# Will this change to a Trainium2 kernel pass its check?

The kernel runs 3 model parts in a row (amd135, samvit, qwen05) on the 8 cores of one Trainium2 chip. It is written with Tile and Bass and kept as a source tree under src/, which a build step joins into one file. The check builds it, runs it in the instruction-level simulator with the race detector on, and compares the outputs with a reference. The source before the change passes.

## The change

~~~diff
--- a/src/amd135/ffn.py
+++ b/src/amd135/ffn.py
@@ -1,9 +1,12 @@
-from src.amd135.config import CHUNKS, EPS, GROUPS
+from src.amd135.config import CHUNKS, EPS, FH, GROUPS
 from src.common import ffn, norm
-from src.common.activate import Gated
+from src.common.env import P
 from src.common.ffn import OTHER, OWN
 from src.common.hidden import Hidden
-ORDER = ((OWN, 0), (OTHER, 0), (OTHER, 1), (OWN, 1))
+from src.common.matmul import HALF
+BLOCKS = FH // P
+PER = HALF // P
+ORDER = [(OWN, b) for b in range(4)] + [(OTHER, b) for b in range(BLOCKS)] + [(OWN, b) for b in range(4, BLOCKS)]
 def run(env, l, talk, xb, window, meanwhile):
     a, pre = env.arena, f"a{l}."
     hT, st = [a[f"{pre}h{i}T"] for i in range(2)], [a[f"{pre}fst{i}"] for i in range(2)]
@@ -18,11 +21,10 @@
     meanwhile()
     env.stream.hold(hT[OTHER][:, 0, :])
     env.stream.open(window)
-    weights = lambda g: [env.stream.get(f"{pre}w_{n}{g}") for n in ("gate", "up")]
-    two = lambda n: [a[f"{pre}{n}{i}"] for i in range(2)]
-    Hidden(env, pre[:-1], ORDER, weights, Gated(env, two("silu"), two("hid"), st), hT, hidT, ((2, 3), (0, 1)), (4, 5)).run()
+    weights = lambda b: [(env.stream.get(f"{pre}w_{n}{b // PER}"), slice(b % PER * P, (b % PER + 1) * P)) for n in ("gate", "up")]
+    Hidden(env, pre[:-1], ORDER, weights, hT, hidT, st).run()
     env.stream.free(*(f"{pre}w_{n}{g}" for g in range(GROUPS) for n in ("gate", "up")))
     down = [env.stream.get(f"{pre}w_down{g}") for g in range(GROUPS)]
-    ffn.finish(env, talk, pre[:-1], xb, hidT, down, (6, 2), last=True)
+    ffn.finish(env, talk, pre[:-1], xb, hidT, st, down, (4, 2), last=True)
     env.stream.free(*(f"{pre}w_down{g}" for g in range(GROUPS)))
 
--- a/src/amd135/plan.py
+++ b/src/amd135/plan.py
@@ -39,8 +39,8 @@
             *(b(f"h{i}T", (P, CHUNKS, P), BF16, (ffn, qkv)[i], ffn) for i in range(2)),
             *(b(f"fst{i}", (P, 16), F32, (ffn, qkv)[i], ffn) for i in range(2)),
             *(b(f"hid{i}T", (P, FH // P, P), BF16, ffn) for i in range(2)),
-            *(b(f"silu{i}", (P, 512), BF16, ffn) for i in range(2)),
-            *(b(f"hid{i}", (P, 512), BF16, ffn) for i in range(2)),
+            *(b(f"bent{i}", (P, P), BF16, ffn) for i in range(2)),
+            *(b(f"{n}{i}", (P, P), F32, ffn) for n in ("gate", "diag", "wide") for i in range(2)),
             b("there", (P, D), F32, ffn),
             b("back", (P, D), F32, qkv, f"a{l + 1}.qkv" if l + 1 < LAYERS else "s.qkv"),
         ]
--- a/src/common/activate.py
+++ b/src/common/activate.py
@@ -1,39 +1,3 @@
-from src.common.env import ACT, ALU
-from src.common.matmul import HALF
 def ready(env, function):
     env.act.activation(env.arena["c.tiny"][:], env.consts.ones[:, :1], function)
-class Gated:
-    def __init__(self, env, silu, hid, scales):
-        self.env, self.silu, self.hid, self.scales = env, silu, hid, scales
-        self.read, self.tiles = [], [*silu, *hid, *scales]
-    def step(self, flow, k, who, g, ps, marks, hid_free):
-        silu, hid, scale = self.silu[k % 2], self.hid[k % 2], self.scales[who][:, 1:2]
-        if k >= 2:
-            flow.wait("act", self.read[k - 2][1])
-        flow.wait("act", marks[0])
-        acted = ("act", flow.mark("act", self.env.act.activation(silu[:], ps[0][:], ACT.Silu, scale=scale)))
-        if hid_free:
-            flow.wait("dve", hid_free)
-        flow.wait("dve", marks[1], acted)
-        mul = self.env.dve.scalar_tensor_tensor(out=hid[:], in0=ps[1][:], scalar=scale, in1=silu[:], op0=ALU.mult, op1=ALU.mult)
-        done = ("dve", flow.mark("dve", mul))
-        self.read.append((acted, done))
-        return done
-class Gelu:
-    def __init__(self, env, pre, hid, bias):
-        self.env, self.pre, self.hid, self.bias = env, pre, hid, bias
-        self.read, self.tiles = [], [*pre, *hid, bias]
-        self.acted = []
-    def step(self, flow, k, who, g, ps, marks, hid_free):
-        pre, hid = self.pre[k % 2], self.hid[k % 2]
-        if k >= 2:
-            flow.wait("dve", self.acted[k - 2])
-        flow.wait("dve", marks[0])
-        add = self.env.dve.tensor_tensor(out=pre[:], in0=ps[0][:], in1=self.bias[:, g * HALF : (g + 1) * HALF], op=ALU.add)
-        self.read.append((("dve", flow.mark("dve", add)),))
-        if hid_free:
-            flow.wait("act", hid_free)
-        flow.wait("act", self.read[k][0])
-        self.acted.append(("act", flow.mark("act", self.env.act.activation(hid[:], pre[:], ACT.Gelu_apprx_tanh))))
-        return self.acted[k]
 
--- a/src/common/ffn.py
+++ b/src/common/ffn.py
@@ -1,18 +1,20 @@
+from src.common.env import ACT, ALU
 from src.common.matmul import project_banks
-from src.common.order import copy_on
 from src.common.routes import WHOLE
 OWN, OTHER = 0, 1
 def share(talk, name, mine, theirs, last=False):
     talk.send(name, lambda r: [(r ^ 1, theirs, mine)], WHOLE, last=last)
     talk.wait(name, WHOLE, [theirs])
-def finish(env, talk, pre, xb, hidT, weights, banks, last):
-    a = env.arena
+def finish(env, talk, pre, xb, hidT, scales, weights, banks, last):
+    a, scale = env.arena, [s[:, 1:2] for s in scales]
     there, back = a[f"{pre}.there"], a[f"{pre}.back"]
     for engine, (cols, ps) in zip(("act", "dve"), project_banks(env, f"{pre}.ps_down", banks[OTHER], hidT[OTHER], weights)):
-        copy_on(env, engine, there[:, cols], ps[:])
+        if engine == "act":
+            env.act.activation(there[:, cols], ps[:], ACT.Copy, scale=scale[OTHER])
+        else:
+            env.dve.tensor_scalar(out=there[:, cols], in0=ps[:], scalar1=scale[OTHER], scalar2=None, op0=ALU.mult)
     share(talk, "y", there[:], back[:], last)
-    out = project_banks(env, f"{pre}.ps_down", banks[OWN], hidT[OWN], weights)
-    for cols, ps in out:
-        env.residual.add(ps[:], cols)
+    for cols, ps in project_banks(env, f"{pre}.ps_down", banks[OWN], hidT[OWN], weights):
+        env.residual.add(ps[:], cols, scale[OWN])
     env.residual.rounded([(slice(None), back)], xb, env.pool)
 
--- a/src/common/hidden.py
+++ b/src/common/hidden.py
@@ -1,59 +1,63 @@
-from src.common.env import BF16, F32, P
-from src.common.matmul import HALF, accumulate
-from src.common.order import alternate
-BLOCKS = HALF // P
+from src.common.env import ACT, ALU, F32, P
+from src.common.ffn import OTHER, OWN
+from src.common.matmul import accumulate
+BANKS = (0, 1, 2, 3, 6)
+LAG = 3
+SPREAD = {3: OWN, 6: OTHER}
 class Hidden:
-    def __init__(self, env, pre, order, weights, activate, hT, hidT, banks, folds):
-        self.env, self.flow, self.order, self.weights, self.activate = env, env.flow, order, weights, activate
-        self.hT, self.hidT = hT, hidT
-        a, n = env.arena, len(weights(0))
-        self.ps = [[a.banks(f"{pre}.psU", b, [P, HALF], F32) for b in pair] for pair in banks]
-        self.psH = [a.banks(f"{pre}.psH", b, [P, BLOCKS, P], BF16) for b in folds]
-        assert all(len(p) == n for p in self.ps)
-        self.products, self.ready, self.folded, self.left = [], [], [], []
+    def __init__(self, env, pre, order, weights, hT, hidT, scales):
+        self.env, self.flow, self.order, self.weights = env, env.flow, order, weights
+        self.hT, self.hidT, self.scales = hT, hidT, scales
+        two = lambda n: [env.arena[f"{pre}.{n}{i}"] for i in range(2)]
+        self.gate, self.bent, self.diag, self.wide = two("gate"), two("bent"), two("diag"), two("wide")
+        self.ps = [env.arena.banks(f"{pre}.psU", b, [P, 2, P], F32) for b in BANKS]
+        self.psS = env.arena.banks(f"{pre}.psS", 7, [P, P], F32)
+        self.products, self.acted, self.done, self.spread = [], [], [], {}
     def run(self):
-        env, tiles = self.env, {}
-        ws = [w for _, g in self.order for w in self.weights(g)]
-        flat = [t for pair in self.ps for t in pair]
+        env, flow, tiles, n = self.env, self.flow, {}, len(self.order)
+        ws = list({id(w): w for _, b in self.order for w, _ in self.weights(b)}.values())
         with env.tc.tile_critical(name="hidden", done=tiles):
-            self.flow.begin()
-            for k in range(len(self.order)):
-                self._step(k)
-            self._fold(len(self.order) - 1)
-            inner = self.activate.tiles
-            shared = [*self.hidT, *self.psH]
-            tiles.update(self.flow.done({"pe": [*self.hT, *ws, *flat, *shared, *inner, env.consts.ident], "act": [*flat, *shared, *inner], "dve": [*flat, *shared, *inner]}))
-    def _step(self, k):
-        who, g = self.order[k]
-        marks = []
-        for i, w in enumerate(self.weights(g)):
-            ps = self.ps[k % 2][i]
-            if k >= 2:
-                self.flow.wait("pe", self.activate.read[k - 2][i])
-            last = accumulate(self.env, ps[:], [(self.hT[who][:, c, :], w[:, c, :]) for c in range(w.shape[1])], last=True)
-            marks.append(("pe", self.flow.mark("pe", last)))
-            if i == 0 and k:
-                self._fold(k - 1)
-        self.products.append(marks)
-        hid_free = self.folded[k - 2] if k >= 2 else None
-        self.ready.append(self.activate.step(self.flow, k, who, g, self.ps[k % 2], marks, hid_free))
-        if k:
-            self._leave(k - 1)
-    def _fold(self, k):
-        if k >= 2:
-            self.flow.wait("pe", self.left[k - 2])
-        self.flow.wait("pe", self.ready[k])
-        hid, ps = self.activate.hid[k % 2], self.psH[k % 2]
-        for b in range(BLOCKS):
-            last = self.env.pe.transpose(ps[:, b, :], hid[:, b * P : (b + 1) * P], self.env.consts.ident[:])
-        self.folded.append(("pe", self.flow.mark("pe", last)))
-        if k == len(self.order) - 1:
-            self._leave(k)
-    def _leave(self, k):
-        who, g = self.order[k]
-        engine = alternate(k, "act", "dve")
-        self.flow.wait(engine, self.folded[k])
-        out = self.hidT[who][:, g * BLOCKS : (g + 1) * BLOCKS, :]
-        copy = self.env.act.copy if engine == "act" else self.env.dve.tensor_copy
-        self.left.append((engine, self.flow.mark(engine, copy(out, self.psH[k % 2][:]))))
+            flow.begin()
+            for k in range(n + LAG + 1):
+                if k < n:
+                    self._product(k)
+                if k in SPREAD:
+                    self._spread(SPREAD[k])
+                if 0 <= k - LAG < n:
+                    self._bend(k - LAG)
+                if k > LAG:
+                    self._multiply(k - LAG - 1)
+            inner = [*self.gate, *self.bent, *self.diag, *self.wide, *self.ps, self.psS]
+            pe, dve = [*self.hT, *ws, env.consts.ones, *inner], [env.consts.ident, *self.scales, self.hidT[OWN], *inner]
+            tiles.update(flow.done({"pe": pe, "act": inner, "dve": dve}))
+            last = max(k for k, (who, _) in enumerate(self.order) if who == OTHER)
+            tiles[flow.sems["dve"], self.done[last][1]] = [self.hidT[OTHER][:]]
+    def _product(self, k):
+        who, b = self.order[k]
+        ps = self.ps[k % len(BANKS)]
+        if k >= len(BANKS):
+            self.flow.wait("pe", self.done[k - len(BANKS)])
+        for i, (w, cols) in enumerate(self.weights(b)):
+            last = accumulate(self.env, ps[:, i, :], [(w[:, c, cols], self.hT[who][:, c, :]) for c in range(w.shape[1])], last=True)
+        self.products.append(("pe", self.flow.mark("pe", last)))
+    def _spread(self, who):
+        env, flow, diag = self.env, self.flow, self.diag[who]
+        scale = self.scales[who][:, 1:2]
+        made = flow.mark("dve", env.dve.tensor_scalar(out=diag[:], in0=env.consts.ident[:], scalar1=scale, scalar2=None, op0=ALU.mult))
+        flow.wait("pe", ("dve", made), *self.spread.values())
+        put = flow.mark("pe", env.pe.matmul(self.psS[:], env.consts.ones[:], diag[:], start=True, stop=True))
+        flow.wait("act", ("pe", put))
+        self.spread[who] = ("act", flow.mark("act", env.act.copy(self.wide[who][:], self.psS[:])))
+    def _bend(self, k):
+        flow, who, gate, bent = self.flow, self.order[k][0], self.gate[k % 2], self.bent[k % 2]
+        flow.wait("dve", self.products[k], self.spread[who], *self.acted[max(k - 2, 0) : max(k - 1, 0)])
+        mul = self.env.dve.tensor_tensor(out=gate[:], in0=self.ps[k % len(BANKS)][:, 0, :], in1=self.wide[who][:], op=ALU.mult)
+        scaled = ("dve", flow.mark("dve", mul))
+        flow.wait("act", scaled, *self.done[max(k - 2, 0) : max(k - 1, 0)])
+        self.acted.append(("act", flow.mark("act", self.env.act.activation(bent[:], gate[:], ACT.Silu))))
+    def _multiply(self, k):
+        flow, (who, b) = self.flow, self.order[k]
+        flow.wait("dve", self.acted[k])
+        mul = self.env.dve.tensor_tensor(out=self.hidT[who][:, b, :], in0=self.ps[k % len(BANKS)][:, 1, :], in1=self.bent[k % 2][:], op=ALU.mult)
+        self.done.append(("dve", flow.mark("dve", mul)))
 
--- a/src/common/residual.py
+++ b/src/common/residual.py
@@ -2,8 +2,9 @@
 class Residual:
     def __init__(self, env, x):
         self.env, self.x, self.due = env, x, None
-    def add(self, term, cols=slice(None)):
-        self.env.dve.tensor_tensor(out=self.x[:, cols], in0=term, in1=self.x[:, cols], op=ALU.add)
+    def add(self, term, cols=slice(None), scale=1.0):
+        x = self.x[:, cols]
+        self.env.dve.scalar_tensor_tensor(out=x, in0=term, scalar=scale, in1=x, op0=ALU.mult, op1=ALU.add)
     def rounded(self, terms, xb, engine):
         x = self.x
         for cols, t in terms:
~~~

## Review

The change rewrites src/common/hidden.py and drops Gated and Gelu from src/common/activate.py. Where is flow defined, with its begin, wait, mark and done?

~~~text
$ grep -rnE 'class Flow|def (begin|wait|mark|done|accumulate|project_banks|banks|hold|open|get|free|ready)\(|Flow\(' src
src/schedule.py:44:    env.flow = Flow(env, "flow")
src/common/arena.py:54:    def banks(self, name, first, shape, dtype):
src/common/flow.py:1:class Flow:
src/common/flow.py:7:    def begin(self):
src/common/flow.py:10:    def mark(self, engine, ins):
src/common/flow.py:14:    def wait(self, engine, *marks):
src/common/flow.py:22:    def done(self, tiles):
src/common/stream.py:42:    def hold(self, arrival):
src/common/stream.py:46:    def open(self, loads, gate=None, thin=False):
src/common/stream.py:77:    def get(self, name):
src/common/stream.py:80:    def free(self, *names):
src/common/activate.py:3:def ready(env, function):
src/common/matmul.py:3:def accumulate(env, out, pairs, last=False):
src/common/matmul.py:12:def project_banks(env, name, bank, hT, weights):
src/common/exchange.py:51:    def wait(self, name, n, acquire):
src/common/exchange.py:57:    def open(self, outs, names):
src/amd135/qkv.py:78:    def free(self):
~~~

What do the untouched lines of src/amd135/ffn.py do with hT, st and the banks before Hidden is built?

~~~text
$ cat -n src/amd135/ffn.py | sed -n '1,40p'
1	from src.amd135.config import CHUNKS, EPS, GROUPS
2	from src.common import ffn, norm
3	from src.common.activate import Gated
4	from src.common.ffn import OTHER, OWN
5	from src.common.hidden import Hidden
6	ORDER = ((OWN, 0), (OTHER, 0), (OTHER, 1), (OWN, 1))
7	def run(env, l, talk, xb, window, meanwhile):
8	    a, pre = env.arena, f"a{l}."
9	    hT, st = [a[f"{pre}h{i}T"] for i in range(2)], [a[f"{pre}fst{i}"] for i in range(2)]
10	    hidT = [a[f"{pre}hid{i}T"] for i in range(2)]
11	    xm = a[pre + "xm"]
12	    norm.rms_squares(env, xm, a[pre + "junk"], st[OWN])
13	    norm.rms_features(env, pre + "psT", xm, hT[OWN], lambda c: env.columns["am"].col("g_m", l * CHUNKS + c), (4, 5))
14	    ffn.share(talk, "hT", hT[OWN][:], hT[OTHER][:])
15	    norm.rms_scale(env, st[OWN], EPS)
16	    ffn.share(talk, "st", st[OWN][:, 0:2], st[OTHER][:, 0:2])
17	    env.residual.settle()
18	    meanwhile()
19	    env.stream.hold(hT[OTHER][:, 0, :])
20	    env.stream.open(window)
21	    weights = lambda g: [env.stream.get(f"{pre}w_{n}{g}") for n in ("gate", "up")]
22	    two = lambda n: [a[f"{pre}{n}{i}"] for i in range(2)]
23	    Hidden(env, pre[:-1], ORDER, weights, Gated(env, two("silu"), two("hid"), st), hT, hidT, ((2, 3), (0, 1)), (4, 5)).run()
24	    env.stream.free(*(f"{pre}w_{n}{g}" for g in range(GROUPS) for n in ("gate", "up")))
25	    down = [env.stream.get(f"{pre}w_down{g}") for g in range(GROUPS)]
26	    ffn.finish(env, talk, pre[:-1], xb, hidT, down, (6, 2), last=True)
27	    env.stream.free(*(f"{pre}w_down{g}" for g in range(GROUPS)))
~~~

Lines 12 to 18 of src/amd135/ffn.py run norm.rms_squares, rms_features on banks (4, 5), two shares, settle and meanwhile before Hidden; flow is built at src/schedule.py line 44 from src/common/flow.py. What do begin, mark, wait and done do with the semaphores there?

~~~text
$ cat -n src/common/flow.py | sed -n '1,50p'
1	class Flow:
2	    def __init__(self, env, name):
3	        self.env = env
4	        self.engines = {"pe": env.pe, "act": env.act, "dve": env.dve}
5	        self.sems = {n: env.tc.alloc_semaphore(f"{name}_{n}") for n in self.engines}
6	        self.begin()
7	    def begin(self):
8	        self.count = dict.fromkeys(self.engines, 0)
9	        self.seen = {n: dict.fromkeys(self.engines, 0) for n in self.engines}
10	    def mark(self, engine, ins):
11	        ins.then_inc(self.sems[engine], 1)
12	        self.count[engine] += 1
13	        return self.count[engine]
14	    def wait(self, engine, *marks):
15	        for other, count in marks:
16	            if other != engine and count > self.seen[engine][other]:
17	                self.engines[engine].wait_ge(self.sems[other], count)
18	                self.seen[engine][other] = count
19	    def follow(self, engine, ins):
20	        count = self.mark(engine, ins)
21	        self.engines[engine].wait_ge(self.sems[engine], count)
22	    def done(self, tiles):
23	        return {(self.sems[e], self.count[e]): [t[:] for t in ts] for e, ts in tiles.items()}
~~~

Flow.wait skips waits on the same engine and begin sets the Python counts to zero without an instruction; done maps (semaphore, count) to tiles. What accumulation flags and bank count do accumulate and project_banks use in src/common/matmul.py?

~~~text
$ cat -n src/common/matmul.py | sed -n '1,40p'
1	from src.common.env import F32, P
2	HALF = 512
3	def accumulate(env, out, pairs, last=False):
4	    pairs = list(pairs)
5	    return [env.pe.matmul(out, l, r, start=i == 0, stop=i == len(pairs) - 1) for i, (l, r) in enumerate(pairs)][-1 if last else 0]
6	def column_groups(width):
7	    return [(c, min(c + HALF, width)) for c in range(0, width, HALF)]
8	def project(env, ps, hT, weights):
9	    chunks = [(w, k) for w in weights for k in range(w.shape[1])]
10	    cols = column_groups(weights[0].shape[2])
11	    return [accumulate(env, ps[:, lo:hi], [(hT[:, c, :], w[:, k, lo:hi]) for c, (w, k) in enumerate(chunks)]) for lo, hi in cols][0]
12	def project_banks(env, name, bank, hT, weights):
13	    out = []
14	    for k, (lo, hi) in enumerate(column_groups(weights[0].shape[2])):
15	        ps = env.arena.banks(name, bank + k, [P, hi - lo], F32)
16	        project(env, ps, hT, [w[:, :, lo:hi] for w in weights])
17	        out.append((slice(lo, hi), ps))
18	    return out
~~~

The change gives the dve semaphore two counts in the done map, one for hidT[OTHER] and one for the tiles of the dve list. What does docs/ say on tile_critical, done and on reuse of semaphores?

~~~text
$ grep -rnE 'tile_critical|critical section|done=|then_inc|semaphore.*(clear|reset|reuse)' docs
(library or docs, not printed)
~~~

The grep points to docs/trainium-docs/programming-models/02-tile.md lines 118 to 141. What does the page say on the tiles of a done map and on several counts of one semaphore?

~~~text
$ cat -n docs/trainium-docs/programming-models/02-tile.md | sed -n '112,175p'
(library or docs, not printed)
~~~

The page says that Tile puts no waits between one body instruction and another; with done=, it still holds a body instruction behind previous work on its operands, and holds later dependents of a listed tile for the value given. That one semaphore may carry two counts is likely. How does src/common/exchange.py order a received st, hT or back tile before its readers?

~~~text
$ cat -n src/common/exchange.py | sed -n '1,75p'
1	from contextlib import contextmanager
2	from concourse import bass
3	from src.common.env import CORES
4	from src.common.routes import PAIR, arms, engines
5	GROUP = [list(range(CORES))]
6	PORT = 4
7	TARGETS = 4
8	def transfers(rank, to, lanes, dst, src, end):
9	    out, rows = [], src.shape[0] // len(lanes)
10	    assert rows % PORT == 0, (src.shape, lanes)
11	    for i, e in enumerate(lanes):
12	        pieces = []
13	        for k in range(rows // PORT):
14	            first = rows * i + PORT * ((k + rank + to) % (rows // PORT))
15	            group = slice(first, first + PORT)
16	            pieces.append(([bass.Src(src[group])], [end(dst[group])]))
17	        out.append(bass.RemoteDMATransfer(dma_engine_mask=1 << e, pieces=pieces))
18	    return out
19	class Talk:
20	    def __init__(self, env, cc, names):
21	        self.env, self.cc = env, cc
22	        self.arrive = dict(zip(names, cc.sems))
23	        self.local, self.spread = cc.sems[len(names) :]
24	        self.sent = []
25	    def send(self, name, moves, width=PAIR, last=False):
26	        self.sent.append((moves, abs(width)))
27	        for rank, places in arms(self.env):
28	            out = [self._transfers(name, rank, to, places[to], width, dst, src) for to, dst, src in moves(rank)]
29	            for k in range(0, len(out), TARGETS):
30	                self.cc.remote_dma_fused([t for ts in out[k : k + TARGETS] for t in ts], local_sem=self.local)
31	            if last:
32	                self._wait_for_reads(rank)
33	    def arrive_at_root(self, waits, last=False):
34	        for rank, _ in arms(self.env):
35	            if last:
36	                self._wait_for_reads(rank)
37	            for name, count, acquire in waits if rank == 0 else []:
38	                self.wait(name, count, acquire)
39	    def _wait_for_reads(self, rank):
40	        done = [(width, src) for moves, width in self.sent for _, _, src in moves(rank)]
41	        if done:
42	            self.cc.wait_inc(self.local, sum(w for w, _ in done), acquire_for_writing=[s for _, s in done], block_collective=True)
43	    def _transfers(self, name, rank, to, at, width, dst, src):
44	        end = lambda ap: bass.Dst(ap, rid=at.rid, pnc=at.pnc, write_sem=self.arrive[name].sem)
45	        return transfers(rank, to, engines(rank, to, width), dst, src, end)
46	    def gather(self, name, dst, src, pattern):
47	        cc = self.cc
48	        n = cc.remote_dma_broadcast_einops(dst, src, remote_sem=self.arrive[name], repeat=pattern, local_sem=self.spread)
49	        cc.wait_inc(self.spread, self.env.pool.remote_dma_broadcast_local_sem_inc, acquire_for_writing=[src], block_collective=True)
50	        self.wait(name, n, [dst])
51	    def wait(self, name, n, acquire):
52	        self.cc.wait_inc(self.arrive[name], n, acquire=acquire)
53	class Exchange:
54	    def __init__(self, env):
55	        self.env = env
56	    @contextmanager
57	    def open(self, outs, names):
58	        args = dict(replica_groups=GROUP, sems=len(names) + 2, shared_outs=[o[:] for o in outs], alternate_barrier_sems=True)
59	        with self.env.tc.collective(**args) as cc:
60	            yield Talk(self.env, cc, names)
~~~

exchange.py line 42 acquires sent sources, st[OWN] among them, for writing at the last share, and the new finish reads scale[OWN] after it. What does acquire_for_writing do to later reads, by the library?

~~~text
$ grep -rnE acquire_for_writing lib/concourse/tile.py
(library or docs, not printed)
~~~

The grep shows acquire_for_writing in lib/concourse/tile.py, among others in lines 733 to 801. Does wait_inc treat the source as written, so that a later DVE read of st[OWN] waits for it or counts as a bad read?

~~~text
$ cat -n lib/concourse/tile.py | sed -n '728,807p'
(library or docs, not printed)
~~~

By the wait_inc docstring in tile.py, naming a source in acquire_for_writing holds this core's later writes of that source, not its reads, so finish may read scale[OWN]. Two groups of matmuls share one psU bank in the new _product, at [:, 0, :] and [:, 1, :], each with start set, and the change calls act.activation with ACT.Copy and a tile as scale. What do the docs state on activation with Copy and on PSUM groups in one bank?

~~~text
$ grep -rnE '\bCopy\b|has_written|pending.zero' docs/trainium-docs/engines
(library or docs, not printed)
~~~

The docs lines show that on TRN2 start clears the has_written bits of the 2 KiB bank, in the 32-partition quadrants written, but not the data, so the finished gate half stays readable. The Copy rule is still open. Which lines in the docs show activation with a scale given per partition, or scalar.mul with a tile factor?

~~~text
$ grep -rnE 'scalar\.mul\(|scale=[a-z_]+\[|scale.*(per-partition|AP)' docs/trainium-docs
(library or docs, not printed)
~~~

Line 101 of the scalar page allows a per-partition scale. Column 1 of st now feeds diag, the down outputs and the residual. Which lines of src/common/norm.py write st columns 0 and 1?

~~~text
$ cat -n src/common/norm.py | sed -n '1,60p'
1	from src.common.env import ACT, ALU
2	from src.common.matmul import column_groups
3	from src.common.root import inverse_root
4	from src.common.transpose import transpose_affine
5	def rms_features(env, name, xb, hT, gain, banks):
6	    return transpose_affine(env, name, banks, xb, hT, gain, None, xb.shape[1] // 128)
7	def rms_squares(env, xb, junk, stats):
8	    for i, (lo, hi) in enumerate(column_groups(xb.shape[1])):
9	        env.act.activation(junk[:, lo:hi], xb[:, lo:hi], ACT.Square, scale=xb.shape[1] ** -0.5, accum_out=stats[:, 2 + i : 3 + i])
10	def rms_scale(env, stats, eps):
11	    env.dve.tensor_tensor(out=stats[:, 0:1], in0=stats[:, 2:3], in1=stats[:, 3:4], op=ALU.add)
12	    inverse_root(env, stats[:, 1:2], stats[:, 0:1], eps)
13	    return stats[:, 1:2]
14	def ln_features(env, pre, x, gain, bias, eps, banks):
15	    a = env.arena
16	    xn, hT, st = a[f"{pre}.xn"], a[f"{pre}.hT"], a[f"{pre}.stats"]
17	    d = x.shape[1]
18	    half = d // 2
19	    first, _ = (env.dve.bn_stats(out=st[:, 2 + 6 * i : 8 + 6 * i], in_=x[:, i * half : (i + 1) * half]) for i in range(2))
20	    env.dve.bn_aggr(out=st[:, 0:2], in_=st[:, 2:14])
21	    inverse_root(env, st[:, 14:15], st[:, 1:2], eps)
22	    env.dve.scalar_tensor_tensor(out=st[:, 15:16], in0=st[:, 0:1], scalar=-1.0, in1=st[:, 14:15], op0=ALU.mult, op1=ALU.mult)
23	    env.dve.tensor_scalar(out=xn[:, :half], in0=x[:, :half], scalar1=st[:, 0:1], scalar2=st[:, 14:15], op0=ALU.subtract, op1=ALU.mult)
24	    env.act.activation(xn[:, half:], x[:, half:], ACT.Identity, scale=st[:, 14:15], bias=st[:, 15:16])
25	    transpose_affine(env, f"{pre}.psT", banks, xn, hT, gain, bias, d // 128)
26	    return hT, first
~~~

norm.py line 12 fills column 1. Other users of banks 6 and 7 stay unread; the arena top was not summed and no rule on ACT.Copy with a scale tile was found. Does the changed kernel pass the check?

## Verdict

1. The change turns Hidden into sixteen transposed block products, moves the up scale behind the down product, and releases hidT[OTHER] at an earlier dve count.
2. Before, activate.read, folded and left ordered the buffers. Now product k waits done[k-5], gate waits acted[k-2], bent waits done[k-2], and the second psS write waits the first ACT copy. The loop appends each mark before its use, and no cycle appears.
3. Early release: DVE writes hidT[OTHER] in _multiply, and done[last] marks the last such write. That two dve counts are legal in one done map is likely.
4. scale[OWN] is read after the last share. exchange.py line 42 acquires it for writing, and by tile.py lines 742 to 744 this holds this core's later writes of it, not its reads, so the read is safe.
5. PSUM: start clears has_written bits, not data, so the gate half survives the up group. Other users of banks 6 and 7 were not listed. Ordering by Tile at the section edges is likely; open.
6. SBUF: the new tiles keep the stage of silu and hid. The new top was not summed; open, likely harmless.
7. Values: st column 1 (norm.py line 12) scales gate through wide and up after down, which is linear. ACT.Copy with a scale tile has no printed rule; the scalar page allows such scales. Open and weightiest, but likely accepted, so it passes.

Forecast: passes.

## The check

~~~text
tile_stack_amd135_samvit_qwen05.py: 51 modules, 1933 lines
Relative error of output 0 in the simulator: 6.333e-03
Relative error of output 1 in the simulator: 7.973e-03
Relative error of output 2 in the simulator: 8.547e-03
1 passed
~~~

## What the pass rests on

The changed kernel passed; largest relative error 8.547e-03, so the three open points did not fail. The wait of PE on done[k - 5] in src/common/hidden.py seems to carry the five psU banks. Where does the library define RaceCondition, and does it go by order or by simulated time?

~~~text
$ grep -rnE 'RaceCondition|SemaphoreRace|vector.clock|happens.before' lib/concourse
(library or docs, not printed)
~~~

The list points to lib/concourse/race_detector.pyi, with RaceCondition at line 41 and PsumBankConflict at line 44; it does not say whether order or time decides. What do the text and the arguments there say of how two accesses are judged, and when is PsumBankConflict raised?

~~~text
$ cat -n lib/concourse/race_detector.pyi | sed -n '36,115p'
(library or docs, not printed)
~~~

race_detector.pyi names engine clocks, and a PsumBankConflict for, among others, two engines' unordered accesses to one PSUM bank in the same 32-partition quadrant, so order likely decides rather than simulated time. Does PE's wait on done[k - 5] alone keep product 5 from overwriting the bank of product 0 before DVE has read it?

In _product of src/common/hidden.py the wait of PE on done[k - len(BANKS)] guards each of the five psU banks: PE may refill a bank after DVE has read both halves. Without it, product 5 writes ps[0], which _bend(0) and _multiply(0) read on DVE. Before product 5, PE has waited in this section for dve count 1, the diag of SPREAD[3]; _bend(0) is count 2, _bend(1) count 3 and _multiply(0) count 4. Nothing orders the overwrite behind those reads, so the race detector should report a data race, likely on PSUM bank 0.

~~~diff
--- a/src/common/hidden.py
+++ b/src/common/hidden.py
@@ -36,7 +36,7 @@
         who, b = self.order[k]
         ps = self.ps[k % len(BANKS)]
         if k >= len(BANKS):
-            self.flow.wait("pe", self.done[k - len(BANKS)])
+            pass
         for i, (w, cols) in enumerate(self.weights(b)):
             last = accumulate(self.env, ps[:, i, :], [(w[:, c, cols], self.hT[who][:, c, :]) for c in range(w.shape[1])], last=True)
         self.products.append(("pe", self.flow.mark("pe", last)))
~~~

The build should succeed; the simulator should stop with a RaceCondition or its subclass PsumBankConflict, likely between a PE matmul that writes psU and a DVE tensor_tensor that reads it, in the hidden section of layer 0.

~~~text
tile_stack_amd135_samvit_qwen05.py: 51 modules, 1933 lines
E   concourse.bass_interp.WorkerRaceCondition: Worker process crashed during simulation: 1 (exit code 1), 2 (exit code 1), 6 (exit code 1)
E   Worker 1 raised bass_rust.PsumBankConflict: PSUM bank conflict (core 0): PE WRITE(a0_psU_38_3069) and the earlier DVE READ(a0_psU_38_3069) both use PSUM bank 0, partitions 0-31, and nothing orders them: the earlier instruction is DVE instruction #89 and engine PE is only synchronized with DVE instructions through #86. Two engines may not access one 2048-byte PSUM bank within the same 32-partition quadrant at the same time, reads included and whether or not their bytes overlap (here partitions 0-127 on DVE and 0-127 on PE): the bank is one single-ported RAM per partition and the hardware does not arbitrate. On trn2 the NEFF runs to completion and NRT reports TRAINIUM_NC_ERROR_TYPE_PSUM_COLLISION (NRT_EXEC_COMPLETED_WITH_ERR, code 1004), a colliding read can return corrupted data and a colliding Activation or DVE write is mostly dropped; measured for every pairing of a PE write, an Activation read or write and a DVE read or write in one block, clean across quadrants and across banks. Order the two with a semaphore wait, or put them on different banks. (neuron-cc's scheduler fences 
E   Prior Instruction I-3152 : DVE TensorTensor wait:S[flow_act]>=19 out=[dt.bfloat16@a0_hid0T_2744_set:[[1024, 128], [1, 128]]] in=[dt.float32@a0_psU_38_3069_set+128:[[256, 128], [1, 128]], dt.bfloat16@a0_bent0_3063_set:[[128, 128], [1, 128]]] op=AluOpType.mult  update:S[flow_dve]++1 layer=timed_kernel
E   Current Instruction I-3153 :  PE Matmult out=[dt.float32@a0_psU_38_3069_set:[[256, 128], [1, 128]]] in=[dt.bfloat16@a0_h1T_567_set:[[768, 128], [1, 128]], dt.bfloat16@a0_w_gate0_1857_set+128:[[3072, 128], [1, 128]]] start_tensor_calc=True stop_tensor_calc=False tile_size=(128, 128) tile_position=(0, 0)  layer=timed_kernel
E   Prior READ AP: PhysicalAccessPattern(ap=[[256, 128], [1, 128]], offset=128, dtype=dt.float32, dynamic_ap_info=None, memref='a0_psU_38_3069', memsetref='a0_psU_38_3069_set', shape_register=None, bass_ap=None)
E   Current WRITE AP: PhysicalAccessPattern(ap=[[256, 128], [1, 128]], offset=0, dtype=dt.float32, dynamic_ap_info=None, memref='a0_psU_38_3069', memsetref='a0_psU_38_3069_set', shape_register=None, bass_ap=None)
E   Prior Instruction Traceback:
E     File "test_sim_stack_amd135_samvit_qwen05.py", line 1161, in test_tile_stack_amd135_samvit_qwen05
E       _rtest()
E     File "test_sim_stack_amd135_samvit_qwen05.py", line 867, in test_tile_stack_amd135_samvit_qwen05
E       _ret = tile_stack_amd135_samvit_qwen05_kernel(tc, ins, outs)
E     File "src/main.py:17, in tile_stack_amd135_samvit_qwen05_kernel
E       schedule__run(env)
E     File "src/schedule.py:63, in schedule__run
E       schedule__amd_layer(env, 0, amd[0], a["a1.xb"], schedule__first_extras)
E     File "src/schedule.py:95, in schedule__amd_layer
E       amd135_ffn__run(env, l, talk, out, window["hidden"], lambda: extras(env, "hidden"))
E     File "src/amd135/ffn.py:25, in amd135_ffn__run
E       common_hidden__Hidden(env, pre[:-1], amd135_ffn__ORDER, weights, hT, hidT, st).run()
E     File "src/common/hidden.py:29, in run
E       self._multiply(k - common_hidden__LAG - 1)
E     File "src/common/hidden.py:61, in _multiply
E       mul = self.env.dve.tensor_tensor(out=self.hidT[who][:, b, :], in0=self.ps[k % len(common_hidden__BANKS)][:, 1, :], in1=self.bent[k % 2][:], op=common_env__ALU.mult)
E   Current Instruction Traceback:
E     File "test_sim_stack_amd135_samvit_qwen05.py", line 1161, in test_tile_stack_amd135_samvit_qwen05
E       _rtest()
E     File "test_sim_stack_amd135_samvit_qwen05.py", line 867, in test_tile_stack_amd135_samvit_qwen05
E       _ret = tile_stack_amd135_samvit_qwen05_kernel(tc, ins, outs)
E     File "src/main.py:17, in tile_stack_amd135_samvit_qwen05_kernel
E       schedule__run(env)
E     File "src/schedule.py:63, in schedule__run
E       schedule__amd_layer(env, 0, amd[0], a["a1.xb"], schedule__first_extras)
E     File "src/schedule.py:95, in schedule__amd_layer
E       amd135_ffn__run(env, l, talk, out, window["hidden"], lambda: extras(env, "hidden"))
E     File "src/amd135/ffn.py:25, in amd135_ffn__run
E       common_hidden__Hidden(env, pre[:-1], amd135_ffn__ORDER, weights, hT, hidT, st).run()
E     File "src/common/hidden.py:23, in run
E       self._product(k)
E     File "src/common/hidden.py:41, in _product
E       last = common_matmul__accumulate(self.env, ps[:, i, :], [(w[:, c, cols], self.hT[who][:, c, :]) for c in range(w.shape[1])], last=True)
E     File "src/common/matmul.py:5, in common_matmul__accumulate
E       return [env.pe.matmul(out, l, r, start=i == 0, stop=i == len(pairs) - 1) for i, (l, r) in enumerate(pairs)][-1 if last else 0]
E   (The other workers' errors are in this exception's `raised`, and on stderr.)
1 failed
~~~

## Why

In src/common/hidden.py the five psU tiles are refilled in turn: from product 5 on, PE waits on flow_dve for done[k - 5], the mark of the DVE multiply that reads the up half of the same bank. With this wait the check printed 1 passed; with it replaced by pass, worker 1 raised PsumBankConflict on PSUM bank 0: a PE matmul of _product wrote psU while PE was synchronized with DVE through #86, and the multiply that read that bank was #89. The runs isolate this wait alone; the other waits in Hidden, the earlier count for hidT[OTHER] and the scaling after the down product were not varied. In these runs, a psU refill held where PE first waited for the bank's last reader, and failed where that wait was removed.

Read before the verdict: src/amd135/ffn.py:1-40, src/common/flow.py:1-50, src/common/matmul.py:1-40, docs/trainium-docs/programming-models/02-tile.md:112-175, src/common/exchange.py:1-75, lib/concourse/tile.py:728-807, src/common/norm.py:1-60.
